# Will this change to a Trainium2 kernel pass its check?

The kernel runs 3 model parts in a row (retnet, hunyuan, clip) on the 8 cores of one Trainium2 chip. It is written with Tile and Bass and kept as a source tree under src/, which a build step joins into one file. The check builds it, runs it in the instruction-level simulator with the race detector on, and compares the outputs with a reference. The source before the change passes.

## The change

~~~diff
--- a/src/common/norms.py
+++ b/src/common/norms.py
@@ -21,18 +21,17 @@
     y0 = (magic - v.view(np.int32) // 2).astype(np.int32).view(np.float32).astype(np.float64)
     r = v.astype(np.float64) * y0 * y0
     mid, half = (r.max() + r.min()) / 2, (r.max() - r.min()) / 2
-    nodes = mid + half * np.cos(np.pi * (np.arange(5) + 0.5) / 5)
-    scale, *rest = np.polyfit(nodes, nodes**-0.5, 4)
+    nodes = mid + half * np.cos(np.pi * (np.arange(4) + 0.5) / 4)
+    scale, *rest = np.polyfit(nodes, nodes**-0.5, 3)
     return float(magic), float(scale), [float(c / scale) for c in reversed(rest)]
 RSQRT_MAGIC, RSQRT_SCALE, RSQRT_COEFFICIENTS = rsqrt_polynomial()
 def rsqrt_dve(L, v, y, r, p):
-    vector, bits, (a0, a1, a2, a3) = L.nc.vector, mybir.dt.int32, RSQRT_COEFFICIENTS
+    vector, bits, (a0, a1, a2) = L.nc.vector, mybir.dt.int32, RSQRT_COEFFICIENTS
     vector.tensor_scalar(y.bitcast(bits), v.bitcast(bits), -0.5, RSQRT_MAGIC, op0=ALU.mult, op1=ALU.add)
     vector.tensor_tensor(r, y, y, op=ALU.mult)
     vector.tensor_tensor(r, r, v, op=ALU.mult)
-    vector.scalar_tensor_tensor(p, r, a3, r, op0=ALU.add, op1=ALU.mult)
-    for a in (a2, a1):
-        vector.scalar_tensor_tensor(p, p, a, r, op0=ALU.add, op1=ALU.mult)
+    vector.scalar_tensor_tensor(p, r, a2, r, op0=ALU.add, op1=ALU.mult)
+    vector.scalar_tensor_tensor(p, p, a1, r, op0=ALU.add, op1=ALU.mult)
     vector.scalar_tensor_tensor(y, p, a0, y, op0=ALU.add, op1=ALU.mult)
     return y
 
--- a/src/hunyuan/loads.py
+++ b/src/hunyuan/loads.py
@@ -71,7 +71,7 @@
     src = L.ins["w_down"].rearrange("(t p) n -> p t n", p=128)
     rooms = ("wdn", "wdn", "wdn_rest")
     L.wdn = [tile(L, room, "w_down", [128, HT, c1 - c0], BF) for room, (c0, c1) in zip(rooms, DOWN_COLS)]
-    w_down = [Load(t, (t[:], src[:, :, c0:c1]), short=True) for t, (c0, c1) in zip(L.wdn, DOWN_COLS)]
+    w_down = [Load(t, (t[:], src[:, :, c0:c1])) for t, (c0, c1) in zip(L.wdn, DOWN_COLS)]
     load_later(L, [*upper, *lower, *L.co_rest, *w_up, *w_down], L.Vall[:])
 def load_later(L, loads, after=None):
     if after is not None:
--- a/src/hunyuan/plan.py
+++ b/src/hunyuan/plan.py
@@ -27,7 +27,7 @@
 late0 w36 R0 late1 E00 R1 M200 E01 M210 M201 E02 M211 M202 E10 M212 V00 R2 M300 E11 V01 M310 M301 E12 M311 V02
 M302 E20 M312 V10 R3 E21 V11 E22 V12 X0 E30 V20 E31 V21 E32 text V22 V30 V31 V32 X1
 """
-ORDER_PROJ = "kv0 tn0 kv1 tn1 vec add2 base tm0 w37 tm1 gain tell o0 o4 o8"
+ORDER_PROJ = "kv0 tn0 kv1 tn1 vec add2 base tm0 w97 tm1 gain tell o0 o4 o8"
 ORDER_CROSS = """
 q0 cob q1 n0 q2 n1 s0 q3 n2 s1 t0 load s2 v0 n3 t1 s3 v1 t2 w22 m0 v2 t3 c0 share3 v3 m1 c1 m2 w14 c2
 """
~~~

## Review

The change touches norms.py, loads.py and plan.py. This look opens src/hunyuan/loads.py: where do the w_down loads get their rooms and waits?

~~~text
$ cat -n src/hunyuan/loads.py | sed -n '1,80p'
1	from src.common.arena import tile
2	from src.common.basics import BF, row_of
3	from src.common.stream import Group, Load, Table, Tiled
4	from src.hunyuan.config import D, D_TXT, DOWN_COLS, E, HID, HT, KT, NT, SL
5	def plan_cond(L):
6	    L.cond = L.keep("cond", [1, SL], BF)
7	    return [Load(L.cond, (L.cond[:], L.ins["cond"][:, :]), queue="scalar")]
8	def plan_early_vectors(L):
9	    ins = L.ins
10	    L.bm01 = tile(L, "early", "bm01", [128, 2, KT], BF)
11	    L.bqkvr = tile(L, "early", "bqkvr", [1, 3 * SL], BF)
12	    L.hrows = tile(L, "early", "hrows", [20, E], BF)
13	    biases = [(L.bqkvr[:, i * SL:(i + 1) * SL], row_of(ins[n])) for i, n in enumerate(("b_q", "b_k", "b_v"))]
14	    heads = [(L.hrows[i:i + 1, :], row_of(ins[n])) for i, n in enumerate(("g_qn", "g_kn", "g_cqn", "g_ckn"))]
15	    return [
16	        Load(L.bm01, (L.bm01[:], ins["b_mod"][0:2 * D].rearrange("(i p t) -> p i t", i=2, t=KT)), queue="scalar"),
17	        Load(L.bqkvr, *biases, queue="scalar"),
18	        Load(L.hrows, *heads, (L.hrows[4:20, :], ins["b_cq"].rearrange("(h e) -> h e", e=E)), queue="scalar"),
19	    ]
20	def plan_late_vectors(L):
21	    ins = L.ins
22	    L.table = Table(L.keep("vrows", [83, 128], BF))
23	    L.table.add("b_mod", ins["b_mod"][2 * D:6 * D])
24	    for name in ("b_o", "b_co", "b_down", "b_up"):
25	        L.table.add(name, ins[name][:])
26	    L.bckv = L.keep("bckv", [128, 2 * SL], BF)
27	    every = [row_of(ins[n]).to_broadcast([128, SL]) for n in ("b_ck", "b_cv")]
28	    return [L.table.load(), Load(L.bckv, (L.bckv[:, 0:SL], every[0]), (L.bckv[:, SL:2 * SL], every[1]))]
29	def plan_wmod(L, c0, n, room, pieces=1, short=False):
30	    m, src = n // pieces, L.ins["w_mod"]
31	    tiles = [(tile(L, room, "wma", [128, m], BF), tile(L, room, "wmb", [48, m], BF)) for _ in range(pieces)]
32	    cols = [slice(c0 + i * m, c0 + i * m + m) for i in range(pieces)]
33	    upper = [Load(wa, (wa[:], src[0:128, c]), short=short) for (wa, _), c in zip(tiles, cols)]
34	    lower = [Load(wb, (wb[:], src[128:176, c]), short=short) for (_, wb), c in zip(tiles, cols)]
35	    return tiles, upper, lower
36	def plan_wqkv(L):
37	    L.wqkv = [tile(L, "wqkv", "wqkv", [128, KT, SL], BF) for _ in range(3)]
38	    sources = (L.ins[name].rearrange("(p t) n -> p t n", t=KT) for name in ("w_q", "w_k", "w_v"))
39	    return [Load(t, (t[:], src), short=True) for t, src in zip(L.wqkv, sources)]
40	def plan_text(L):
41	    L.memx = tile(L, "text", "memx", [128, 2, D_TXT], BF)
42	    L.wckv = tile(L, "text", "wckv", [128, 2, 8, SL], BF)
43	    weights = [(L.wckv[:, i, :, :], L.ins[n].rearrange("(p t) n -> p t n", t=8)) for i, n in enumerate(("w_ck", "w_cv"))]
44	    mem = L.ins["mem"].rearrange("(t p) n -> p t n", p=128)
45	    return [Load(L.memx, (L.memx[:], mem), short=True), Load(L.wckv, *weights, short=True)]
46	def plan_square(L, name, room, rows="(t p) n -> p t n", per=2, short=False):
47	    w = Tiled(lambda k: tile(L, room, name, [128, k, D], BF), KT, per)
48	    return w, w.loads(L.ins[name].rearrange(rows, p=128), short)
49	def first_plan(L):
50	    L.wm01, upper, lower = plan_wmod(L, 0, 22 * 128, "wm01", pieces=2, short=True)
51	    return [
52	        Group("cond", *plan_cond(L)), Group("early", *plan_early_vectors(L)),
53	        *(Group(f"m01 {i}", load) for i, load in enumerate(upper)), Group("m01 rest", *lower),
54	    ]
55	def load_qkv(L):
56	    L.wm2, *m2 = plan_wmod(L, 22 * 128, 11 * 128, "wm2", short=True)
57	    load_later(L, [*plan_wqkv(L), *m2[0], *m2[1], *plan_text(L), *plan_late_vectors(L)])
58	def load_wo_wcq(L):
59	    L.wo, plan_o = plan_square(L, "w_o", "wo", rows="(p t) n -> p t n")
60	    L.wcq, plan_cq = plan_square(L, "w_cq", "wcq")
61	    load_later(L, [*plan_o, *plan_cq], L.x[NT - 1][:])
62	def load_wco(L):
63	    L.wco, plan_co = plan_square(L, "w_co", "wco")
64	    L.co_rest = plan_co[4:]
65	    for load in plan_co[:4]:
66	        load_later(L, [Load(load.tile, *load.parts, short=True)])
67	def load_third(L):
68	    L.wm345, upper, lower = plan_wmod(L, 33 * 128, 33 * 128, "wm345")
69	    L.wup = Tiled(lambda k: tile(L, "wup", "w_up", [128, k, HID], BF), KT, 3)
70	    w_up = L.wup.loads(L.ins["w_up"].rearrange("(t p) n -> p t n", p=128))
71	    src = L.ins["w_down"].rearrange("(t p) n -> p t n", p=128)
72	    rooms = ("wdn", "wdn", "wdn_rest")
73	    L.wdn = [tile(L, room, "w_down", [128, HT, c1 - c0], BF) for room, (c0, c1) in zip(rooms, DOWN_COLS)]
74	    w_down = [Load(t, (t[:], src[:, :, c0:c1]), short=True) for t, (c0, c1) in zip(L.wdn, DOWN_COLS)]
75	    load_later(L, [*upper, *lower, *L.co_rest, *w_up, *w_down], L.Vall[:])
76	def load_later(L, loads, after=None):
77	    if after is not None:
78	        L.stream.hold(after)
79	    for load in loads:
80	        for out, src in load.parts:
~~~

Load's short flag is set per load in loads.py and w_down loses it at line 74, but the printed lines do not show what the flag does; rooms wdn, wdn, wdn_rest are set at line 72. This look opens src/common/stream.py: what does short change?

~~~text
$ cat -n src/common/stream.py | sed -n '1,80p'
1	from contextlib import contextmanager
2	from src.common.order import after as wait_for
3	from src.common.order import seen_by
4	RING = 28
5	DMA = 16
6	SHORT = 352
7	def in_runs(out, src):
8	    n, every = out.shape[-1], slice(None)
9	    count = next(c for c in range(1, n + 1) if n % c == 0 and n // c <= SHORT)
10	    cols = [slice(i * n // count, (i + 1) * n // count) for i in range(count)]
11	    if len(out.shape) == 4:
12	        parts = [(every, every, i, c) for i in range(out.shape[2]) for c in cols]
13	    elif len(out.shape) == 3 and count == 1 and out.shape[1] * n > SHORT:
14	        parts = [(every, slice(i, None, 2)) for i in range(2)]
15	    else:
16	        parts = [(every,) * (len(out.shape) - 1) + (c,) for c in cols]
17	    return [(out[p], src[p]) for p in parts]
18	class Load:
19	    def __init__(self, tile, *parts, queue="sync", short=False):
20	        self.tile, self.queue = tile, queue
21	        self.parts = [piece for part in parts for piece in in_runs(*part)] if short else parts
22	class Group:
23	    def __init__(self, name, *loads, behind=None, marked=False):
24	        self.name, self.loads, self.behind, self.marked = name, loads, behind, marked
25	        self.count = DMA * sum(len(load.parts) for load in loads)
26	        self.by_pool = any(load.queue == "gpsimd" for load in loads)
27	class Tiled:
28	    def __init__(self, make, n, per):
29	        self.per = per
30	        self.chunks = [(k0, min(per, n - k0), make(min(per, n - k0))) for k0 in range(0, n, per)]
31	    def row(self, kt):
32	        return self.chunks[kt // self.per][2][:, kt % self.per]
33	    def loads(self, src, short=False):
34	        return [Load(t, (t[:], src[:, k0:k0 + k]), short=short) for k0, k, t in self.chunks]
35	class Table:
36	    def __init__(self, rows):
37	        self.rows, self.parts, self.at, self.used = rows, [], {}, 0
38	    def add(self, name, *vectors):
39	        self.at.setdefault(name, self.used)
40	        for src in vectors:
41	            n = src.shape[0] // 128
42	            self.parts.append((self.rows[self.used:self.used + n, :], src.rearrange("(m p) -> m p", p=128)))
43	            self.used += n
44	    def load(self):
45	        return Load(self.rows, *self.parts)
46	class Stream:
47	    def __init__(self, tc):
48	        self.tc, self.nc = tc, tc.nc
49	        self.ring = [tc.alloc_semaphore(f"load{i}") for i in range(RING)]
50	        self.turn, self.loads = 0, []
51	    def semaphore(self, group):
52	        if group.marked or group.by_pool:
53	            return self.tc.alloc_semaphore("load_" + group.name)
54	        self.turn += 1
55	        return self.ring[(self.turn - 1) % RING]
56	    @contextmanager
57	    def section(self, name, plan, done=None):
58	        assert sum(not (g.marked or g.by_pool) for g in plan) <= RING, "two groups in flight would share a semaphore"
59	        marks = {g.name: (self.semaphore(g), g.count) for g in plan}
60	        finished = [] if done is not None else plan
61	        done = {} if done is None else done
62	        done.update({marks[g.name]: [load.tile[:] for load in g.loads if g in finished] for g in plan if not g.marked})
63	        with self.nc.named_scope("load_" + name), self.tc.tile_critical(name=name, done=done):
64	            for e in plan:
65	                for load in e.loads:
66	                    queue = getattr(self.nc, load.queue)
67	                    if e.behind is not None:
68	                        queue.wait_ge(*marks[e.behind])
69	                    for out, src in load.parts:
70	                        queue.dma_start(out=out, in_=src).then_inc(marks[e.name][0], DMA)
71	            yield marks
72	    def wait(self, engine, mark, name):
73	        with self.tc.tile_critical(name=name, done={}):
74	            engine.wait_ge(*mark)
75	    def load(self, out, src, queue="sync", after=None, depth=None, reason="loads go between the exchanges"):
76	        dma = getattr(self.nc, queue).dma_start(out=out, in_=src)
77	        if depth is not None:
78	            if len(self.loads) >= depth:
79	                wait_for(self, dma, self.loads[-depth], "limit the loads in flight")
80	            self.loads.append(dma)
~~~

The change alters ORDER_PROJ in src/hunyuan/plan.py from w37 to w97, and nothing printed so far shows what a w token means. This look asks what plan.py holds around the orders.

~~~text
$ cat -n src/hunyuan/plan.py | sed -n '1,80p'
1	from src.common.basics import F32
2	from src.common.planner import Cost, Fork, act, mm
3	from src.common.order import run
4	from src.common.tensor import warm_up
5	from src.hunyuan.attn import early_max, exp_scores, late_max, max_row, maxima, share_mix, weigh_values
6	from src.hunyuan.config import D, DOWN_COLS, HT
7	from src.hunyuan.cross import (
8	    add_co_bias, co_part, cq_group, cq_norm, cross_scores, cross_turn, cross_values, turn_mix2,
9	)
10	from src.hunyuan.ffn import (
11	    add_up_pe, down_finish, down_matmul, down_move, down_part, down_send, gate_and_residual, send_rows, up_second,
12	)
13	from src.hunyuan.loads import load_third
14	from src.hunyuan.mod import (
15	    finish_mod01, finish_mod2, norm_table, open_mod, share_mod01, share_mod2, share_mod345, silu_cond,
16	)
17	from src.hunyuan.oproj import o_group, residual_base, turn_mix
18	from src.hunyuan.qkv import alloc_heads, ln_apply, ln_stats, qk_turn, qkv_matmul, qkv_norm, turn_tiles
19	from src.hunyuan.text import text_gain, text_kv, text_norm, text_share, text_turn
20	from src.hunyuan.vectors import spread_qkv_bias, early_vectors, turn_head_vectors, turn_vectors
21	def warm_pe(L, n, b):
22	    warm_up(L, L.arena.bank("warm", [128, 512], F32, b), n)
23	ORDER_QKV = """
24	mm2 tq0 tq1 norm2 ln4 ap4 mm3 tq2 turn4 norm3 ln5 ap5 mm4 turn5 tq3 norm4 mm5 norm5 max1 tq4 share2 tq5
25	"""
26	ORDER_ATTENTION = """
27	late0 w36 R0 late1 E00 R1 M200 E01 M210 M201 E02 M211 M202 E10 M212 V00 R2 M300 E11 V01 M310 M301 E12 M311 V02
28	M302 E20 M312 V10 R3 E21 V11 E22 V12 X0 E30 V20 E31 V21 E32 text V22 V30 V31 V32 X1
29	"""
30	ORDER_PROJ = "kv0 tn0 kv1 tn1 vec add2 base tm0 w37 tm1 gain tell o0 o4 o8"
31	ORDER_CROSS = """
32	q0 cob q1 n0 q2 n1 s0 q3 n2 s1 t0 load s2 v0 n3 t1 s3 v1 t2 w22 m0 v2 t3 c0 share3 v3 m1 c1 m2 w14 c2
33	"""
34	ORDER_UP = "d0 d1 u0 u1 f0 u2 u3 f11 u4 u5"
35	ORDER_DOWN = "d2 f2 d3 f3 d4 f4 d5 f5"
36	RANK_DOWN = {2: -2, 3: -2, 4: 0.15, 5: 0.5}
37	LAST_PRODUCT = "d5"
38	LATE_SUM = 5.5
39	def down_steps(L, word):
40	    kind, tt = word[0], int(word[1])
41	    step = lambda name: run(L, name, STEPS)
42	    if kind == "d":
43	        for i, (c0, c1) in enumerate(DOWN_COLS):
44	            yield Cost(("pe", mm(c1 - c0, HT)), rank=RANK_DOWN[tt])
45	            step(f"p{tt}{i}")
46	            def move(i=i, cost=act(c1 - c0), last=c1 == D):
47	                yield Cost(("act", cost), rank=-2)
48	                step(f"e{tt}{i}")
49	                if last:
50	                    yield Cost(("pool", 0.3), ("ring", 2.4), join=True, sets=("sum", tt), lag=LATE_SUM, rank=-2)
51	                    step(f"give{tt}")
52	            yield Fork(move())
53	    else:
54	        def finish():
55	            yield Cost(("pe", 0.9), needs=[("sum", tt)], rank=-2)
56	            step(f"sum{tt}")
57	            yield Cost(("dve", 0.7), join=True, rank=-2)
58	            step(f"gated{tt}")
59	            yield Cost(("pool", 0.3), ("ring", 2.2), join=True, sets=("rows", tt), lag=2.5, rank=-2)
60	            step(f"hand{tt}")
61	        yield Fork(finish())
62	SHARE = {0: share_mod01, 2: share_mod2, 3: share_mod345}
63	ADD = {0: finish_mod01, 2: finish_mod2}
64	STEPS = {
65	    "cond": silu_cond, "open": open_mod, "table": norm_table, "early": early_vectors, "heads": alloc_heads,
66	    "share": lambda L, k: SHARE[k](L),
67	    "add": lambda L, k: ADD[k](L), "w": warm_pe,
68	    "turn": turn_tiles, "bias": spread_qkv_bias, "ln": ln_stats, "ap": ln_apply, "mm": qkv_matmul, "norm": qkv_norm,
69	    "hv": turn_head_vectors, "tq": qk_turn, "max": early_max,
70	    "late": late_max, "E": exp_scores, "V": weigh_values, "M": maxima, "R": max_row, "X": share_mix, "text": text_turn,
71	    "kv": text_kv, "tn": text_norm, "vec": turn_vectors, "base": residual_base, "tm": turn_mix, "gain": text_gain,
72	    "tell": text_share, "o": o_group,
73	    "q": cq_group, "cob": add_co_bias, "n": cq_norm, "s": cross_scores, "t": cross_turn, "v": cross_values,
74	    "load": load_third, "m": turn_mix2, "c": co_part,
75	    "u": up_second, "d": down_matmul, "f": down_finish,
76	    "p": down_part, "e": down_move, "give": down_send, "sum": add_up_pe, "gated": gate_and_residual, "hand": send_rows,
77	}
~~~

Short splits a part into runs of at most 352 columns through in_runs; token w maps to warm_pe with a count and a bank. This look opens src/common/tensor.py: does the count of warm_up alter anything besides the number of matmuls?

~~~text
$ cat -n src/common/tensor.py | sed -n '1,70p'
1	from src.common.basics import ACT, ALU, ENG, bcast
2	def warm_up(L, ps, n):
3	    for _ in range(n):
4	        L.nc.tensor.matmul(ps[:], L.ones[:], bcast(L.ones[:], 1, ps.shape[-1] // 128), start=True, stop=True)
5	def product(L, out, pairs):
6	    pairs = list(pairs)
7	    for i, (lhs, rhs) in enumerate(pairs):
8	        one = L.nc.tensor.matmul(out, lhs, rhs, start=i == 0, stop=i == len(pairs) - 1)
9	    return one
10	def accumulate(L, slots):
11	    for out, lhs, rhs, opens, last in slots:
12	        L.nc.tensor.matmul(out, lhs, rhs, start=opens, stop=last, skip_group_check=True)
13	def affine(L, engine, dst, src, scale=None, bias=None):
14	    scaled = {} if scale is None else {"scale": scale}
15	    if engine == ENG.Activation:
16	        if bias is not None:
17	            return L.nc.scalar.activation(dst, src, ACT.Identity, bias=bias, **scaled)
18	        return L.nc.scalar.activation(dst, src, ACT.Copy, **scaled) if scaled else L.nc.scalar.copy(dst, src)
19	    if scale is None and bias is None:
20	        return L.nc.vector.tensor_copy(dst, src)
21	    if scale is None:
22	        return L.nc.vector.tensor_scalar(dst, src, bias, None, op0=ALU.add)
23	    return L.nc.vector.tensor_scalar(dst, src, scale, bias, op0=ALU.mult, **({} if bias is None else {"op1": ALU.add}))
~~~

The change to norms.py cuts the polynomial from five nodes to four. This look asks what the whole of src/common/norms.py holds.

~~~text
$ cat -n src/common/norms.py | sed -n '1,80p'
1	import numpy as np
2	from concourse import mybir
3	from src.common.basics import ACT, ALU
4	from src.common.tensor import product
5	def row_moments(L, src, stats, mv, parts=1):
6	    n = src.shape[-1] // parts
7	    for i in range(parts):
8	        L.nc.vector.bn_stats(stats[:, 6 * i:6 * i + 6], src[:, n * i:n * i + n])
9	    L.nc.vector.bn_aggr(mv, stats[:, 0:6 * parts])
10	def feature_sum(L, ps, values):
11	    product(L, ps[:], ((L.ones[:], values[:, m]) for m in range(values.shape[1])))
12	    return ps
13	def rsqrt_pool(L, out, v):
14	    L.nc.gpsimd.tensor_tensor(out=out, in0=v, in1=L.neghalf[0:v.shape[0], :].to_broadcast(list(v.shape)), op=ALU.pow)
15	def rsqrt_act(L, out, v, scale, eps):
16	    L.nc.scalar.activation(out, v, ACT.Ln, bias=eps[0:out.shape[0], 0:1], scale=scale)
17	    L.nc.scalar.activation(out, out, ACT.Exp, scale=-0.5)
18	def rsqrt_polynomial():
19	    magic = 0x5F37642F
20	    v = np.exp2(np.linspace(0, 2, 20001)[:-1]).astype(np.float32)
21	    y0 = (magic - v.view(np.int32) // 2).astype(np.int32).view(np.float32).astype(np.float64)
22	    r = v.astype(np.float64) * y0 * y0
23	    mid, half = (r.max() + r.min()) / 2, (r.max() - r.min()) / 2
24	    nodes = mid + half * np.cos(np.pi * (np.arange(5) + 0.5) / 5)
25	    scale, *rest = np.polyfit(nodes, nodes**-0.5, 4)
26	    return float(magic), float(scale), [float(c / scale) for c in reversed(rest)]
27	RSQRT_MAGIC, RSQRT_SCALE, RSQRT_COEFFICIENTS = rsqrt_polynomial()
28	def rsqrt_dve(L, v, y, r, p):
29	    vector, bits, (a0, a1, a2, a3) = L.nc.vector, mybir.dt.int32, RSQRT_COEFFICIENTS
30	    vector.tensor_scalar(y.bitcast(bits), v.bitcast(bits), -0.5, RSQRT_MAGIC, op0=ALU.mult, op1=ALU.add)
31	    vector.tensor_tensor(r, y, y, op=ALU.mult)
32	    vector.tensor_tensor(r, r, v, op=ALU.mult)
33	    vector.scalar_tensor_tensor(p, r, a3, r, op0=ALU.add, op1=ALU.mult)
34	    for a in (a2, a1):
35	        vector.scalar_tensor_tensor(p, p, a, r, op0=ALU.add, op1=ALU.mult)
36	    vector.scalar_tensor_tensor(y, p, a0, y, op0=ALU.add, op1=ALU.mult)
37	    return y
~~~

Three features of the change need their readers listed: the constants RSQRT, the function rsqrt_dve and the wdn tiles. This look asks where in src they appear, together with the rooms wdn and wdn_rest and DOWN_COLS.

~~~text
$ grep -rnE 'rsqrt|RSQRT|wdn|DOWN_COLS' src
src/retnet/stats.py:3:from src.common.norms import rsqrt_pool
src/retnet/stats.py:24:    rsqrt_pool(L, L.rs[:, cols], L.mse[:, cols])
src/retnet/attn.py:3:from src.common.norms import row_moments, rsqrt_pool
src/retnet/attn.py:34:    rsqrt_pool(L, rstd[:], ve[:])
src/retnet/ffn.py:5:from src.common.norms import RSQRT_SCALE, rsqrt_dve
src/retnet/ffn.py:14:    s = RSQRT_SCALE ** 2
src/retnet/ffn.py:17:    rsqrt_dve(L, mse[:], L.rs2[b][:], r[:], p[:])
src/retnet/ffn.py:32:        product(L, ps[:], ((L.hidT[b][:, j], L.wdn.row(j)[:, c:c + DV]) for j in range(NE)))
src/retnet/loads.py:73:    L.wdn = Tiled(lambda n: tile(L, "wdn", "wdn", [P, n, D], BF), NE, 2)
src/retnet/loads.py:74:    for load in L.wdn.loads(L.ins["w_down"].rearrange("(p j) n -> p j n", j=NE)):
src/hunyuan/cross.py:3:from src.common.norms import feature_sum, rsqrt_act
src/hunyuan/cross.py:47:    rsqrt_act(L, L.rq[:, hs], ss[:], 1.0 / E, L.eps)
src/hunyuan/cross.py:116:    rsqrt_act(L, L.rstd[:], var[:], 1.0 / D, L.eps)
src/hunyuan/config.py:14:DOWN_COLS = ((0, 512), (512, 1024), (1024, D))
src/hunyuan/plan.py:6:from src.hunyuan.config import D, DOWN_COLS, HT
src/hunyuan/plan.py:43:        for i, (c0, c1) in enumerate(DOWN_COLS):
src/hunyuan/ffn.py:7:from src.hunyuan.config import AHEAD, D, DOWN_COLS, HALF, HT, KT, NT, OWN, SL
src/hunyuan/ffn.py:78:    for i in range(len(DOWN_COLS)):
src/hunyuan/ffn.py:86:    c0, c1 = DOWN_COLS[i]
src/hunyuan/ffn.py:88:    product(L, d[:, 0:c1 - c0], ((L.hid[:, ht, tt, :], L.wdn[i][:, ht, :]) for ht in range(HT)))
src/hunyuan/ffn.py:91:    (part, banks), (c0, c1) = L.sums[tt], DOWN_COLS[i]
src/hunyuan/loads.py:4:from src.hunyuan.config import D, D_TXT, DOWN_COLS, E, HID, HT, KT, NT, SL
src/hunyuan/loads.py:72:    rooms = ("wdn", "wdn", "wdn_rest")
src/hunyuan/loads.py:73:    L.wdn = [tile(L, room, "w_down", [128, HT, c1 - c0], BF) for room, (c0, c1) in zip(rooms, DOWN_COLS)]
src/hunyuan/loads.py:74:    w_down = [Load(t, (t[:], src[:, :, c0:c1]), short=True) for t, (c0, c1) in zip(L.wdn, DOWN_COLS)]
src/hunyuan/qkv.py:4:from src.common.norms import rsqrt_act
src/hunyuan/qkv.py:37:        rsqrt_act(L, rstd, mv[:, 1:2], 1.0, L.eps)
src/hunyuan/qkv.py:91:    rsqrt_act(L, ss, ss, 1.0 / E, L.eps)
src/common/memory_map.py:23:    ("r.wdn",       16384, "r.out",   "r.down"),
src/common/memory_map.py:62:    ("h.wdn",       12288, "h.cross", "h.down"),
src/common/memory_map.py:63:    ("h.wdn_rest",   4608, "h.cross", "h.down"),
src/common/norms.py:13:def rsqrt_pool(L, out, v):
src/common/norms.py:15:def rsqrt_act(L, out, v, scale, eps):
src/common/norms.py:18:def rsqrt_polynomial():
src/common/norms.py:27:RSQRT_MAGIC, RSQRT_SCALE, RSQRT_COEFFICIENTS = rsqrt_polynomial()
src/common/norms.py:28:def rsqrt_dve(L, v, y, r, p):
src/common/norms.py:29:    vector, bits, (a0, a1, a2, a3) = L.nc.vector, mybir.dt.int32, RSQRT_COEFFICIENTS
src/common/norms.py:30:    vector.tensor_scalar(y.bitcast(bits), v.bitcast(bits), -0.5, RSQRT_MAGIC, op0=ALU.mult, op1=ALU.add)
src/clip/tokens.py:4:from src.common.norms import row_moments, rsqrt_dve
src/clip/tokens.py:42:    rstd = rsqrt_dve(k, var[:], *(one[:] for one in rest))
(45 lines in all)
~~~

norms.py line 25 names the leading coefficient scale, and line 36 forms the inverse root divided by it; that coefficient of x**-0.5 is positive at degree four and negative at degree three. The printed part of the list shows calls at retnet/ffn.py line 17 and clip/tokens.py line 42. This look asks how the first uses RSQRT_SCALE and whether a sign survives.

~~~text
$ cat -n src/retnet/ffn.py | sed -n '1,60p'
1	from src.common.arena import bank, scratch
2	from src.common.basics import ACT, ALU, AXX, BF, ENG, F32, P
3	from src.common.exchange import pattern
4	from src.common.handover import STATS
5	from src.common.norms import RSQRT_SCALE, rsqrt_dve
6	from src.common.tensor import affine, product
7	from src.common.turns import turn_rows
8	from src.retnet.config import CW, D, DV, EPS_RMS, NCORES, NE, NJ
9	def second_rms(L, b):
10	    nc = L.nc
11	    ss = scratch(L, "small", "ss2", [P, 1])
12	    nc.vector.reduce_sum(out=ss[:], in_=L.x1r[b][:, :, NJ * P:].bitcast(F32).rearrange("p c o -> p (c o)"), axis=AXX)
13	    mse, r, p = (scratch(L, "small", name, [P, 1]) for name in ("mse2", "ve", "negm"))
14	    s = RSQRT_SCALE ** 2
15	    nc.vector.tensor_scalar(out=mse[:], in0=ss[:], scalar1=1.0 / D / s, scalar2=EPS_RMS / s, op0=ALU.mult, op1=ALU.add)
16	    L.rs2[b] = scratch(L, "small", "rs2", [P, 1])
17	    rsqrt_dve(L, mse[:], L.rs2[b][:], r[:], p[:])
18	def up_proj(L, b):
19	    L.u_ps[b] = bank(L, "all", [P, DV])
20	    product(L, L.u_ps[b][:], (
21	        (L.x1r[b][:, c, j * P:(j + 1) * P].bitcast(BF), L.wup[:, c, j, :]) for c in range(NCORES) for j in range(NJ)))
22	def gelu(L, b):
23	    L.hid[b] = scratch(L, "hid", "hid", [P, DV], BF)
24	    L.nc.scalar.activation(L.hid[b][:], L.u_ps[b][:], ACT.Gelu_apprx_tanh, scale=L.rs2[b][:])
25	def turn_hid(L, b):
26	    L.hidT[b] = scratch(L, "hid", f"hidT{b}", [P, NE, P], BF, 1)
27	    turn_rows(L, bank(L, "all", [P, NE, P], BF), L.hid[b], L.hidT[b], NE)
28	def down_proj(L, b):
29	    part = scratch(L, "parts", "part", [P, D], BF, 3)
30	    for c in range(0, D, DV):
31	        ps = bank(L, "all", [P, DV])
32	        product(L, ps[:], ((L.hidT[b][:, j], L.wdn.row(j)[:, c:c + DV]) for j in range(NE)))
33	        affine(L, ENG.Activation, part[:, c:c + DV], ps[:])
34	    L.to_ffn.share(("sum", b), L.recv[b][:], part[:], pattern("R p (S n) -> S p R n", n=CW))
35	def add_up(L, b):
36	    r, t = L.recv[b], scratch(L, "sum", "sum", [P, 4, CW], n=1)
37	    L.nc.vector.tensor_tensor(out=t[:], in0=r[:, 0:4], in1=r[:, 4:8], op=ALU.add)
38	    L.nc.vector.tensor_tensor(out=t[:, 0:2], in0=t[:, 0:2], in1=t[:, 2:4], op=ALU.add)
39	    L.nc.vector.tensor_tensor(out=t[:, 0], in0=t[:, 0], in1=t[:, 1], op=ALU.add)
40	    finish(L, b, t[:, 0])
41	def add_up_pe(L, b):
42	    L.sum_ps[b] = bank(L, "sum", [P, CW])
43	    product(L, L.sum_ps[b][:], ((L.ident[:], L.recv[b][:, i]) for i in range(NCORES)))
44	def finish_pe(L, b):
45	    finish(L, b, L.sum_ps[b][:])
46	def finish(L, b, total):
47	    y, stats = L.y[:, b, 0:CW].bitcast(BF), L.y[:, b, CW:].bitcast(F32)
48	    L.nc.vector.tensor_tensor(out=y, in0=total, in1=L.x1[b][:], op=ALU.add)
49	    for j in range(NJ):
50	        L.nc.vector.bn_stats(stats[:, j * STATS:(j + 1) * STATS], y[:, j * P:(j + 1) * P])
51	    L.rows.send(b, b, L.y[:, b])
~~~

retnet/ffn.py lines 14 to 17 square the scale, so its sign is lost there while the returned value still carries it. The earlier list of rsqrt matches was cut, so readers of the scale may be missing from it. This look asks for the complete list in src of RSQRT_SCALE, RSQRT_COEFFICIENTS and rsqrt_dve, so that each caller of the shortened polynomial is known.

~~~text
$ grep -rnE 'RSQRT_SCALE|RSQRT_COEFFICIENTS|rsqrt_dve|rsqrt_polynomial' src
src/retnet/ffn.py:5:from src.common.norms import RSQRT_SCALE, rsqrt_dve
src/retnet/ffn.py:14:    s = RSQRT_SCALE ** 2
src/retnet/ffn.py:17:    rsqrt_dve(L, mse[:], L.rs2[b][:], r[:], p[:])
src/common/norms.py:18:def rsqrt_polynomial():
src/common/norms.py:27:RSQRT_MAGIC, RSQRT_SCALE, RSQRT_COEFFICIENTS = rsqrt_polynomial()
src/common/norms.py:28:def rsqrt_dve(L, v, y, r, p):
src/common/norms.py:29:    vector, bits, (a0, a1, a2, a3) = L.nc.vector, mybir.dt.int32, RSQRT_COEFFICIENTS
src/clip/tokens.py:4:from src.common.norms import row_moments, rsqrt_dve
src/clip/tokens.py:42:    rstd = rsqrt_dve(k, var[:], *(one[:] for one in rest))
src/clip/norm.py:4:from src.common.norms import RSQRT_SCALE, feature_sum, rsqrt_dve
src/clip/norm.py:31:    rstd = rsqrt_dve(k, var[:], *(one[:] for one in rest))
src/clip/norm.py:33:    nc.vector.scalar_tensor_tensor(cg[:], bcast(rstd, 1, MT), RSQRT_SCALE, cg[:], op0=ALU.mult, op1=ALU.mult)
src/clip/vectors.py:4:from src.common.norms import RSQRT_SCALE
src/clip/vectors.py:33:    nc.vector.tensor_scalar(cols[:, 0], raw[:, 0], RSQRT_SCALE, None, op0=ALU.mult)
~~~

The token words are run by src.common.order.run, imported in plan.py line 3. This look asks how run splits a token such as w97 into arguments.

~~~text
$ cat -n src/common/order.py | sed -n '1,60p'
1	from concourse import mybir
2	def after(L, later, earlier, reason):
3	    info = mybir.DependencyInfo(mybir.DependencyClass.Sync, mybir.DependencyReason.DATA)
4	    L.tc.add_manual_dep(later.ins, earlier.ins.name, info, reason=reason)
5	def apart(L, later, earlier, reason):
6	    L.tc.declare_no_dep(later.ins, earlier.ins, reason=reason)
7	def seen_by(engine, *aps):
8	    return engine.keepalive_nop([engine.lower_ap(ap) for ap in aps])
9	def seen_by_sync(L, tiles):
10	    return seen_by(L.nc.sync, *(t[:] for t in tiles))
11	def chain(*steps):
12	    def both(L, b):
13	        for step in steps:
14	            step(L, b)
15	    return both
16	def run(L, order, steps):
17	    for word in order.split():
18	        name = word.rstrip("0123456789")
19	        steps[name](L, *map(int, word[len(name):]))
20	def scoped(fn):
21	    def run_scoped(L, *args, **how):
22	        tag = fn.__name__ + "_".join(str(a) for a in args if isinstance(a, (int, str)))
23	        with L.nc.named_scope(tag):
24	            return fn(L, *args, **how)
25	    return run_scoped
~~~

order.py lines 16 to 19 split w97 into the digits 9 and 7, so warm_pe runs 9 matmuls on bank 7, against 3 on bank 7 before. Complete readers of the scale include clip/norm.py line 33 and clip/vectors.py line 33. This look asks whether clip/norm.py applies the signed scale, so that the sign cancels there.

~~~text
$ cat -n src/clip/norm.py | sed -n '1,50p'
1	import concourse.bass as bass
2	from src.common.arena import bank
3	from src.common.basics import ACT, ALU, BF, ENG, F32, P, bcast
4	from src.common.norms import RSQRT_SCALE, feature_sum, rsqrt_dve
5	from src.common.planner import Cost, act, beside, dve, mm
6	from src.common.tensor import affine
7	from src.clip.config import DIM, EPS, GROUP, MT, VECTORS
8	def layer_norm(k, ch, l, which):
9	    nc, no = k.nc, ch.own
10	    cols = MT * no
11	    x, h = k.t[f"x_{ch.name}"], k.t[f"h{'am'[which]}_{ch.name}"]
12	    gain, bias = k.col(("g_a", "g_m")[which], l), k.col(("b_a", "b_m")[which], l)
13	    yield Cost(("act", act(cols)), join=True, takes=("ln_x",), rank=1)
14	    xb, sq = (k.scratch(name, [P, MT, no], BF) for name in ("ln_x", "ln_sq"))
15	    c, cg = (k.scratch(name, [P, MT, no], F32) for name in ("ln_c", "ln_cg"))
16	    var, *rest = (k.scratch(name, [P, no], F32) for name in ("ln_var", "rs_y", "rs_r", "rs_p"))
17	    affine(k, ENG.Activation, xb[:], x[:])
18	    yield Cost(("pe", 0.4), join=True, bank="t", keep=True, rank=1)
19	    ps = feature_sum(k, bank(k, "t", [P, no]), xb)
20	    yield Cost(("dve", dve(cols * 1.2)), join=True, free=True, rank=1)
21	    nc.vector.scalar_tensor_tensor(c[:], bcast(ps[:], 1, MT), -1.0 / DIM, x[:], op0=ALU.mult, op1=ALU.add)
22	    yield beside(
23	        Cost(("pool", 0.1 + cols / 500), rank=1),
24	        lambda: nc.gpsimd.tensor_tensor(cg[:], c[:], bcast(gain, 2, no), op=ALU.mult))
25	    yield Cost(("act", act(cols)), join=True, rank=1)
26	    nc.scalar.activation(sq[:], c[:], ACT.Square)
27	    yield Cost(("pe", 0.4), join=True, bank="t", keep=True, rank=1)
28	    ps = feature_sum(k, bank(k, "t", [P, no]), sq)
29	    yield Cost(("dve", 8 * dve(no, 0.19)), join=True, free=True, rank=1)
30	    nc.vector.tensor_scalar(var[:], ps[:], 1.0 / DIM, EPS, op0=ALU.mult, op1=ALU.add)
31	    rstd = rsqrt_dve(k, var[:], *(one[:] for one in rest))
32	    yield Cost(("dve", 2 * dve(cols * 1.1, 0.14)), gather=True, frees=("ln_x",), rank=1)
33	    nc.vector.scalar_tensor_tensor(cg[:], bcast(rstd, 1, MT), RSQRT_SCALE, cg[:], op0=ALU.mult, op1=ALU.mult)
34	    k.sends.release(("h", ch.name))
35	    own = h[:, bass.ds(k.rank[ENG.DVE], 1), :, :].rearrange("p o m t -> p (o m) t")
36	    k.plan.mark = nc.vector.tensor_tensor(own, cg[:], bcast(bias, 2, no), op=ALU.add)
37	def add_bias(k, ch, l, name):
38	    x = k.t[f"x_{ch.name}"]
39	    yield beside(
40	        Cost(("pool", 0.1 + MT * ch.own / 500), rank=4, needs=[("cols", VECTORS[name][0])]),
41	        lambda: k.nc.gpsimd.tensor_tensor(x[:], x[:], bcast(k.col(name, l), 2, ch.own), op=ALU.add))
42	def reduce_partials(k, ch, which, arrival, out=None):
43	    nc, cols = k.nc, MT * ch.own
44	    yield Cost(("pe", mm(cols, GROUP)), bank="t", keep=True, needs=[arrival, ("residual", ch.name)], gather=True, rank=1)
45	    x, part, recv = k.t[f"x_{ch.name}"], k.t[f"part_{ch.name}"], k.t[f"recv{which}_{ch.name}"]
46	    ps = bank(k, "t", [P, MT, ch.own])
47	    own = part[:, bass.ds(k.rank[ENG.PE], 1), :, :].rearrange("p o m t -> p (o m) t")
48	    nc.tensor.matmul(ps[:], k.ident[:], own, start=True, stop=False)
49	    for j in range(GROUP - 1):
50	        nc.tensor.matmul(ps[:], k.ident[:], recv[:, j], start=False, stop=j == GROUP - 2)
~~~

norm.py line 33 multiplies by the signed scale once, so the sign cancels there. This look asks where second_rms, gelu and rs2 of retnet are reached in src and whether anything flips the sign of rs2.

~~~text
$ grep -rnE 'second_rms|rs2\b|gelu\b|L\.hid\[b\]|u_ps' src/retnet
src/retnet/layer.py:14:    "rs rv leps qk_ps v_ps g_ps qk V sg st_ps pT mix_ps ln mixg mixT mr o_ps x1 x1b x1s x1r rs2 u_ps hid hidT recv "
src/retnet/plan.py:3:from src.retnet.ffn import add_up, add_up_pe, down_proj, finish_pe, gelu, second_rms, turn_hid, up_proj
src/retnet/plan.py:28:    "O": chain(out_proj, residual), "X": send_x1, "U": chain(second_rms, up_proj, gelu),
src/retnet/ffn.py:9:def second_rms(L, b):
src/retnet/ffn.py:16:    L.rs2[b] = scratch(L, "small", "rs2", [P, 1])
src/retnet/ffn.py:17:    rsqrt_dve(L, mse[:], L.rs2[b][:], r[:], p[:])
src/retnet/ffn.py:19:    L.u_ps[b] = bank(L, "all", [P, DV])
src/retnet/ffn.py:20:    product(L, L.u_ps[b][:], (
src/retnet/ffn.py:22:def gelu(L, b):
src/retnet/ffn.py:23:    L.hid[b] = scratch(L, "hid", "hid", [P, DV], BF)
src/retnet/ffn.py:24:    L.nc.scalar.activation(L.hid[b][:], L.u_ps[b][:], ACT.Gelu_apprx_tanh, scale=L.rs2[b][:])
src/retnet/ffn.py:27:    turn_rows(L, bank(L, "all", [P, NE, P], BF), L.hid[b], L.hidT[b], NE)
~~~

The retnet grep shows rs2 reaching the GELU at ffn.py line 24 with no later factor. The words that contain U were not seen; the chain in plan.py line 28 is the one printed use of second_rms, and a run of U is likely. Among the open points are the completion semaphores of plain loads and the tolerance of the comparison. Does the changed kernel give wrong values through the sign of rs2?

## Verdict

1. The change fits rsqrt with a cubic, loads w_down unsplit, and raises the warm-up matmuls in ORDER_PROJ from 3 to 9.
2. Warm-up: order.py lines 17-19 read w37 as count 3, bank 7 and w97 as count 9, bank 7. tensor.py line 4 repeats one matmul on one tile, so bank and position are unchanged.
3. w_down: short only selects in_runs (stream.py line 21). Tiles, rooms and the hold on L.Vall (loads.py line 75) stay, and the parts cover the same columns. The library's completion semaphores and any transfer-size limit were not seen; this stays open, with small weight.
4. Polynomial: rsqrt_dve returns the inverse root divided by RSQRT_SCALE, the leading coefficient. For x**-0.5 it is positive at degree four and negative at degree three.
5. In clip/norm.py the sign cancels: line 33 multiplies by RSQRT_SCALE.
6. In retnet/ffn.py lines 14-15 divide by RSQRT_SCALE squared. The root of that factor is the absolute scale, so before, division by the positive scale gave plus rsqrt. Now rs2 is minus rsqrt.
7. Line 24 passes rs2 as the GELU scale, giving gelu(-u), which no printed line undoes. Words running U were not seen, nor the tolerance; likely both expose it. This weighs most: wrong values.

Forecast: wrong values.

## The check

~~~text
tile_stack_retnet_hunyuan_clip.py: 50 modules, 3166 lines
Relative error of output 0 in the simulator: 6.707e-01
Relative error of output 1 in the simulator: 6.549e-01
Relative error of output 2 in the simulator: 5.995e-01
E   AssertionError: relative error 6.706963e-01 > 2e-2 in output 0
E   assert 0.6706962895498423 < 0.02
1 failed
~~~

## Finding the cause

The run gives relative errors of 0.67, 0.65 and 0.60 in outputs 0, 1 and 2 against a limit of 2e-2, which agrees with a flipped sign that feeds on. This look asks for the exact lines of norms.py now in place, so that the sign can be repaired without another instruction.

~~~text
$ cat -n src/common/norms.py | sed -n '16,40p'
16	    L.nc.scalar.activation(out, v, ACT.Ln, bias=eps[0:out.shape[0], 0:1], scale=scale)
17	    L.nc.scalar.activation(out, out, ACT.Exp, scale=-0.5)
18	def rsqrt_polynomial():
19	    magic = 0x5F37642F
20	    v = np.exp2(np.linspace(0, 2, 20001)[:-1]).astype(np.float32)
21	    y0 = (magic - v.view(np.int32) // 2).astype(np.int32).view(np.float32).astype(np.float64)
22	    r = v.astype(np.float64) * y0 * y0
23	    mid, half = (r.max() + r.min()) / 2, (r.max() - r.min()) / 2
24	    nodes = mid + half * np.cos(np.pi * (np.arange(4) + 0.5) / 4)
25	    scale, *rest = np.polyfit(nodes, nodes**-0.5, 3)
26	    return float(magic), float(scale), [float(c / scale) for c in reversed(rest)]
27	RSQRT_MAGIC, RSQRT_SCALE, RSQRT_COEFFICIENTS = rsqrt_polynomial()
28	def rsqrt_dve(L, v, y, r, p):
29	    vector, bits, (a0, a1, a2) = L.nc.vector, mybir.dt.int32, RSQRT_COEFFICIENTS
30	    vector.tensor_scalar(y.bitcast(bits), v.bitcast(bits), -0.5, RSQRT_MAGIC, op0=ALU.mult, op1=ALU.add)
31	    vector.tensor_tensor(r, y, y, op=ALU.mult)
32	    vector.tensor_tensor(r, r, v, op=ALU.mult)
33	    vector.scalar_tensor_tensor(p, r, a2, r, op0=ALU.add, op1=ALU.mult)
34	    vector.scalar_tensor_tensor(p, p, a1, r, op0=ALU.add, op1=ALU.mult)
35	    vector.scalar_tensor_tensor(y, p, a0, y, op0=ALU.add, op1=ALU.mult)
36	    return y
~~~

The words of the retnet order that run U were left open before the run. This look asks where src holds a word U followed by a digit.

~~~text
$ grep -rnE '\bU[0-9]' src
src/retnet/layer.py:2:from src.common.basics import BF, P, U16
src/retnet/layer.py:39:        L.x1r[b] = tile(L, "x1r", f"x1r{b}", [P, NCORES, NJ * P + 2], U16)
src/retnet/layer.py:52:        L.x1r[b] = tile(L, "x1r_late", f"x1r{b}", [P, NCORES, NJ * P + 2], U16)
src/retnet/layer.py:60:    L.y = tile(L, "y", "y", [P, NB, width], U16)
src/retnet/layer.py:61:    L.own_rows = tile(L, "own_rows", "own_rows", [NB * P // NCORES, NCORES, CW], U16)
src/retnet/layer.py:62:    tiles = [tile(L, "rows", f"rows{b}", [P, NCORES, width], U16) for b in range(NB)]
src/retnet/loads.py:3:from src.common.basics import BF, ENG, F32, P, U16
src/retnet/loads.py:24:    L.xown = tile(L, "mix", "xown", [P, LATER_W], U16, at=ROOM_XST)
src/retnet/loads.py:25:    L.xall = tile(L, "xts", "xall", [P, NCORES, LATER_W], U16, at=len(FIRST) * XT_ROOM)
src/retnet/out.py:2:from src.common.basics import ACT, ALU, BF, F32, P, U16, bcast
src/retnet/out.py:15:    L.x1s[b] = scratch(L, "sends", "x1s", [P, NJ * P + 2], U16, 3)
src/schedule.py:8:        ("r", "O3 X2 U0 X3 O4 t0 U1 X4"), ("h", "open cond"), ("r", "D0 O5"), ("h", "share0 early"), ("r", "t1 X5"),
src/schedule.py:10:    "ffn": (("r", "U2 D1 t2 U3 F0 D2 t3 U4 F1"), ("h", "table ln0 ap0"), ("r", "D3 t4 U5")),
src/common/basics.py:4:U16 = mybir.dt.uint16
src/common/basics.py:13:BYTES = {BF: 2, U16: 2, F32: 4}
~~~

Lines 33 to 35 of norms.py use scalar_tensor_tensor with add and then mult, in that order. This look asks how the library defines scalar_tensor_tensor.

~~~text
$ grep -rnE 'def scalar_tensor_tensor' lib/concourse
(library or docs, not printed)
~~~

A repair could use scalar_tensor_tensor with mult for both operations on DVE. This look asks which lines of src already call it with op0 and op1 both mult, to show that this form passes in the build.

~~~text
$ grep -rnE 'scalar_tensor_tensor\(.*op0=ALU.mult, op1=ALU.mult' src
src/clip/norm.py:33:    nc.vector.scalar_tensor_tensor(cg[:], bcast(rstd, 1, MT), RSQRT_SCALE, cg[:], op0=ALU.mult, op1=ALU.mult)
~~~

schedule.py lines 8 and 10 run U0 to U5, which answers the open question; the definition of scalar_tensor_tensor was not printed, and norm.py line 33 already calls scalar_tensor_tensor with mult twice. Does fitting the cubic in minus r, which makes the leading coefficient positive, bring the outputs within 2e-2?

The message names output 0 with relative error 0.67 against 2e-2. norms.py line 25 now fits x**-0.5 with a cubic, whose leading coefficient, RSQRT_SCALE, is negative, and rsqrt_dve returns the inverse root divided by it. retnet/ffn.py lines 14-15 pre-divide by the square of RSQRT_SCALE, which compensates the magnitude and not the sign. Thus rs2 is minus the inverse root, and line 24 computes gelu(-u) for U0 to U5 of schedule.py lines 8 and 10. Uses in clip multiply by RSQRT_SCALE and cancel the sign. The change from degree 4 to degree 3 set it off. Fitting the same cubic in minus r makes the leading coefficient positive, and forming minus r costs no further instruction.

~~~diff
--- a/src/common/norms.py
+++ b/src/common/norms.py
@@ -22,14 +22,14 @@
     r = v.astype(np.float64) * y0 * y0
     mid, half = (r.max() + r.min()) / 2, (r.max() - r.min()) / 2
     nodes = mid + half * np.cos(np.pi * (np.arange(4) + 0.5) / 4)
-    scale, *rest = np.polyfit(nodes, nodes**-0.5, 3)
+    scale, *rest = np.polyfit(-nodes, nodes**-0.5, 3)
     return float(magic), float(scale), [float(c / scale) for c in reversed(rest)]
 RSQRT_MAGIC, RSQRT_SCALE, RSQRT_COEFFICIENTS = rsqrt_polynomial()
 def rsqrt_dve(L, v, y, r, p):
     vector, bits, (a0, a1, a2) = L.nc.vector, mybir.dt.int32, RSQRT_COEFFICIENTS
     vector.tensor_scalar(y.bitcast(bits), v.bitcast(bits), -0.5, RSQRT_MAGIC, op0=ALU.mult, op1=ALU.add)
     vector.tensor_tensor(r, y, y, op=ALU.mult)
-    vector.tensor_tensor(r, r, v, op=ALU.mult)
+    vector.scalar_tensor_tensor(r, r, -1.0, v, op0=ALU.mult, op1=ALU.mult)
     vector.scalar_tensor_tensor(p, r, a2, r, op0=ALU.add, op1=ALU.mult)
     vector.scalar_tensor_tensor(p, p, a1, r, op0=ALU.add, op1=ALU.mult)
     vector.scalar_tensor_tensor(y, p, a0, y, op0=ALU.add, op1=ALU.mult)
~~~

The kernel should build and the three outputs likely fall below the 2e-2 limit, since rs2 regains its positive sign while clip keeps a consistent scale. The cubic, the unsplit w_down loads and the nine warm-up matmuls remain in place.

~~~text
tile_stack_retnet_hunyuan_clip.py: 50 modules, 3166 lines
Relative error of output 0 in the simulator: 4.580e-03
Relative error of output 1 in the simulator: 5.367e-03
Relative error of output 2 in the simulator: 6.740e-03
1 passed
~~~

The fix was run again with one part left out at a time (lines of the changed kernel):
- src/common/norms.py:25: needed; without it: E   AssertionError: relative error 2.894749e+00 > 2e-2 in output 0
- src/common/norms.py:32: needed; without it: E   AssertionError: relative error 2.391592e+00 > 2e-2 in output 0

## Why

In src/common/norms.py, rsqrt_dve returns the inverse root divided by RSQRT_SCALE, the leading coefficient of the fit to x**-0.5. The cubic made it negative. src/retnet/ffn.py lines 14-15 divide by its square, so tile rs2 came out negated and line 24 took the GELU of the negated argument; src/clip/norm.py line 33 multiplies by RSQRT_SCALE itself, so there the sign cancels. The changed kernel failed with 0.67 in output 0; fitting the cubic in minus r, with r negated to match, gave 4.58e-3, with warm-up and w_down loads as changed. Leaving out either edit failed, but then fit and r disagree, so those runs do not isolate rs2.

In these runs the squared correction in second_rms failed with a negative leading coefficient and held with a positive one whose fit matched the sign of r.

Read before the verdict: src/hunyuan/loads.py:1-80, src/common/stream.py:1-80, src/hunyuan/plan.py:1-80, src/common/tensor.py:1-70, src/common/norms.py:1-80, src/retnet/ffn.py:1-60, src/common/order.py:1-60, src/clip/norm.py:1-50.
